# Will this change to a Trainium2 kernel pass its check?

The kernel runs 3 model parts in a row (unet, mamba780, pythia1b) on the 8 cores of one Trainium2 chip. It is written with Tile and Bass and kept as a source tree under src/, which a build step joins into one file. The check builds it, runs it in the instruction-level simulator with the race detector on, and compares the outputs with a reference. The source before the change passes.

## The change

~~~diff
--- a/src/mamba/layer.py
+++ b/src/mamba/layer.py
@@ -15,13 +15,16 @@
     gather(k.tc, [(a["ma.pays"][:, :, :].bitcast(WORDS), a["ma.pay"][:, :].bitcast(WORDS), "R p n -> S p R n", None)])
     prep.wrap(k)
     def fill(s, part):
-        if not part:
-            return mix.rest(k, s)
-        mix.squares(k, s)
-        rows.partial(k, s, 0, 4)
+        if part:
+            s.act.hold(k.nc.tensor)
+            rows.partial(k, s, 0, 4)
+        else:
+            mix.rest(k, s)
     tail.finish(k, fill)
 def more_rows(k, s, part):
-    rows.partial(k, s, *((4, 7), (7, 12))[part])
+    if not part:
+        mix.squares(k, s)
+    rows.partial(k, s, *((4, 6), (6, 12))[part])
 def exchange_rows(k):
     part, parts = (k.arena[n][:, :, :].bitcast(WORDS) for n in ("ma.part", "ma.parts"))
     scatter(k.tc, parts, part.rearrange("p s x -> p (s x)"), "R p (S x) -> S p R x", stream=ROWS)
--- a/src/mamba/mix.py
+++ b/src/mamba/mix.py
@@ -2,6 +2,7 @@
 from src.common.pe import group
 from src.common.pe import turn as turn_tiles
 from src.common.arena import F32
+from src.common.tables import LOGS, preload
 from src.mamba.config import HEADS, IN, POS, SEG, TAIL, VAL
 from src.mamba.plan import G_O, SQUARES
 ALU = mybir.AluOpType
@@ -67,6 +68,7 @@
             s.pe.done(wz, h)
         s.dve.hold(T, faded)
         made.append(heads(k, s, m, False))
+    preload(k, LOGS)
     for m in range(VAL):
         gate(k, s, m, *made[m], cols, gated[m])
     tensors = [a["ma." + n] for n in ("uc", "sg", "y", "y2", "yg", "vd", "fade", "link")]
--- a/src/mamba/project.py
+++ b/src/mamba/project.py
@@ -1,6 +1,7 @@
 from concourse import mybir
 from src.common.pe import group
 from src.common.tables import EXP, SILU, SOFTPLUS, preload
+from src.common.warm import busy
 from src.mamba import decay, mix, plan, prep
 from src.mamba.config import GET, HEADS, IN, POS, PUT, TAIL, TAPS, VAL
 ALU = mybir.AluOpType
@@ -115,6 +116,7 @@
         mix.turn(k, s, 2, soft)
         s.dve.hold(T, max(faded, *s.values))
         made = [mix.heads(k, s, m, True) for m in range(VAL)]
+        busy(k, s, 5)
         for m in range(VAL):
             mix.gate(k, s, m, made[-1][0], made[m][1], slice(POS - TAIL, POS), gated)
         s.dve.owns(up)
--- a/src/mamba/tail.py
+++ b/src/mamba/tail.py
@@ -2,7 +2,7 @@
 from src.common.arena import F32
 from src.common.norm import rsqrt_act
 from src.common.pe import group
-from src.common.tables import LOGS, SILU, preload
+from src.common.tables import SILU, preload
 from src.mamba.config import INNER, POS, TAIL, VAL
 ALU = mybir.AluOpType
 PART, SUM = 3, 4
@@ -31,13 +31,13 @@
     with k.sections.open("ma.finish") as s:
         preload(k, SILU)
         fill(s, 0)
-        preload(k, LOGS)
         s.pe.up(group(T, bank[:, 0:N], ((a["ident"][:, :], pays[:, r, 0:N]) for r in range(8))))
         s.dve.up(V.tensor_reduce(out=tot[:, :], in_=squares(pays[:, :, :]).rearrange("p r c -> p c r"), axis=mybir.AxisListType.X, op=ALU.add))
         s.dve.hold(nc.scalar)
         rsqrt_act(k, s, tot[:, :], tot[:, :], 1.0 / INNER)
         s.act.hold(V)
         s.pe.hold(V)
+        fill(s, 1)
         sums = bank[:, 0:N].rearrange("p (n t) -> p n t", t=TAIL)
         scale = tot[:, 0:TAIL].unsqueeze(1).to_broadcast([128, 12, TAIL])
         mid = a["ma.mid"]
@@ -47,7 +47,6 @@
         s.dve.chain(V)
         s.dve.up(V.tensor_copy(out=xp[:, 12:16, :], in_=xp[:, 0:4, :]))
         s.dve.done(xp)
-        fill(s, 1)
         s.pe.owns(a["ident"])
         s.dve.owns(mid, res)
         s.all_own(pays, tot, bank)
~~~

## Review

The diff moves mix.squares from fill to more_rows, changes the two rows.partial ranges of more_rows, and moves the fill(s, 1) call within tail.finish. This look opens src/mamba/tail.py, the file of that last hunk: which tiles, banks and waits stand around both places of fill(s, 1), and who calls with part 0 and 1?

~~~text
$ cat -n src/mamba/tail.py | sed -n '1,70p'
1	from concourse import mybir
2	from src.common.arena import F32
3	from src.common.norm import rsqrt_act
4	from src.common.pe import group
5	from src.common.tables import LOGS, SILU, preload
6	from src.mamba.config import INNER, POS, TAIL, VAL
7	ALU = mybir.AluOpType
8	PART, SUM = 3, 4
9	N = 12 * TAIL
10	def squares(pay):
11	    return pay.bitcast(F32)[..., N // 2 : N // 2 + TAIL]
12	def partial(k):
13	    nc, a = k.nc, k.arena
14	    T, V, y2, yg, wo, ones, pay = nc.tensor, nc.vector, a["ma.y2"], a["ma.yg"], a["ma.wo"], a["ones"], a["ma.pay"]
15	    bank, last = a.bank[PART], slice(POS - TAIL, POS)
16	    with k.sections.open("ma.partial") as s:
17	        tiles = range(VAL)
18	        group(T, bank[:, N : N + TAIL], ((ones[:, :], y2[:, m, last]) for m in tiles))
19	        for n in range(12):
20	            ins = group(T, bank[:, TAIL * n : TAIL * n + TAIL], ((wo[:, m, 128 * n : 128 * n + 128], yg[:, m, last]) for m in tiles))
21	        s.pe.hold(V, s.pe.up(ins))
22	        s.dve.up(V.tensor_copy(out=pay[:, 0:N], in_=bank[:, 0:N]))
23	        s.dve.up(V.tensor_copy(out=squares(pay[:, :]), in_=bank[:, N : N + TAIL]))
24	        s.dve.done(pay)
25	        s.pe.owns(y2, yg, wo, ones)
26	        s.all_own(bank)
27	def finish(k, fill):
28	    nc, a = k.nc, k.arena
29	    T, V, pays, tot, xp, res = nc.tensor, nc.vector, a["ma.pays"], a["ma.tot"], a["xp"], a["ma.res"]
30	    bank = a.bank[SUM]
31	    with k.sections.open("ma.finish") as s:
32	        preload(k, SILU)
33	        fill(s, 0)
34	        preload(k, LOGS)
35	        s.pe.up(group(T, bank[:, 0:N], ((a["ident"][:, :], pays[:, r, 0:N]) for r in range(8))))
36	        s.dve.up(V.tensor_reduce(out=tot[:, :], in_=squares(pays[:, :, :]).rearrange("p r c -> p c r"), axis=mybir.AxisListType.X, op=ALU.add))
37	        s.dve.hold(nc.scalar)
38	        rsqrt_act(k, s, tot[:, :], tot[:, :], 1.0 / INNER)
39	        s.act.hold(V)
40	        s.pe.hold(V)
41	        sums = bank[:, 0:N].rearrange("p (n t) -> p n t", t=TAIL)
42	        scale = tot[:, 0:TAIL].unsqueeze(1).to_broadcast([128, 12, TAIL])
43	        mid = a["ma.mid"]
44	        s.dve.up(V.tensor_tensor(out=mid[:, :, :], in0=sums, in1=scale, op=ALU.mult))
45	        s.dve.chain(V)
46	        s.dve.up(V.tensor_tensor(out=xp[:, 0:12, :], in0=mid[:, :, :], in1=res[:, :, :], op=ALU.add))
47	        s.dve.chain(V)
48	        s.dve.up(V.tensor_copy(out=xp[:, 12:16, :], in_=xp[:, 0:4, :]))
49	        s.dve.done(xp)
50	        fill(s, 1)
51	        s.pe.owns(a["ident"])
52	        s.dve.owns(mid, res)
53	        s.all_own(pays, tot, bank)
~~~

The diff calls mix.squares from more_rows and adds a preload of LOGS before the gate loop of src/mamba/mix.py. This look opens that file: what do rest, heads and gate read and write, on which engine, and which waits guard them?

~~~text
$ cat -n src/mamba/mix.py | sed -n '1,80p'
1	from concourse import mybir
2	from src.common.pe import group
3	from src.common.pe import turn as turn_tiles
4	from src.common.arena import F32
5	from src.mamba.config import HEADS, IN, POS, SEG, TAIL, VAL
6	from src.mamba.plan import G_O, SQUARES
7	ALU = mybir.AluOpType
8	ACT = mybir.ActivationFunctionType
9	TURN, LAST = (2, 3), 6
10	GATE, SUM, SQ = (0, 1), (6, 7, 2), 3
11	REST = POS - TAIL
12	def turn(k, s, m, soft):
13	    nc, a = k.nc, k.arena
14	    T, V, uc, vd, dt, half = nc.tensor, nc.vector, a["ma.uc"], a["ma.vd"], a["ma.dt"], a.half(TURN[m % 2])
15	    s.act.hold(T, soft[m])
16	    if m == 2:
17	        s.dve.hold(T, s.values[0])
18	    s.pe.hold(V, s.pe.up(turn_tiles(T, half, (uc[:, m, 128 * i : 128 * i + 128] for i in range(3)), a["ident"][:, :])))
19	    heads = lambda ap: ap.rearrange("p i (h e) -> p i h e", e=64)
20	    step = dt[:, :, 2 * m : 2 * m + 2].unsqueeze(3).to_broadcast([128, 3, 2, 64])
21	    src = half[:, 0:POS].rearrange("p (i c) -> p i c", i=3)
22	    s.values.append(s.dve.up(V.tensor_tensor(out=heads(vd[:, :, 128 * m : 128 * m + 128]), in0=heads(src), in1=step, op=ALU.mult)))
23	def spans(tail):
24	    return [(SEG[i + 1] - TAIL, SEG[i + 1]) if tail else (SEG[i], SEG[i + 1] - TAIL) for i in range(3)]
25	def fade(k, s, first, last, tail):
26	    a, V = k.arena, k.nc.vector
27	    for lo, hi in spans(tail):
28	        part = a["ma.fade"][:, first:last, lo:hi]
29	        n = s.dve.up(V.tensor_tensor(out=part, in0=part, in1=a["ma.link"][:, lo:hi].unsqueeze(1).to_broadcast([128, last - first, hi - lo]), op=ALU.mult))
30	    return n
31	def heads(k, s, m, tail):
32	    a, T = k.arena, k.nc.tensor
33	    bank, at = (a.bank[LAST], TAIL * m) if tail else (a.bank[SUM[m]], 0)
34	    for b in (0, 1):
35	        head = 2 * m + b
36	        for i, (lo, hi) in enumerate(spans(tail)):
37	            out = bank[64 * b : 64 * b + 64, at : at + TAIL] if tail else bank[64 * b : 64 * b + 64, 128 * i : REST]
38	            ins = T.matmul(out, lhsT=a["ma.vd"][:, i, 64 * head : 64 * head + 64], rhs=a["ma.fade"][:, head, lo:hi], start=i == 0, stop=i == 2)
39	    return s.pe.up(ins), bank[:, at : at + (TAIL if tail else REST)]
40	def gate(k, s, m, summed, sums, cols, gated):
41	    nc, a = k.nc, k.arena
42	    V, A = nc.vector, nc.scalar
43	    uc, sg, y, y2, yg, col = (a["ma." + n] for n in ("uc", "sg", "y", "y2", "yg", "col"))
44	    s.pe.hold(V, summed)
45	    s.dve.up(V.scalar_tensor_tensor(out=y2[:, m, cols], in0=uc[:, m, cols], scalar=a["ma.skip"][:, m : m + 1], in1=sums, op0=ALU.mult, op1=ALU.add))
46	    s.dve.chain(V)
47	    s.act.hold(V, gated)
48	    s.dve.hold(A, s.dve.up(V.tensor_tensor(out=y[:, m, cols], in0=y2[:, m, cols], in1=sg[:, m, cols], op=ALU.mult)))
49	    s.act.up(A.activation(out=y2[:, m, cols], in_=y[:, m, cols], func=ACT.Square))
50	    s.act.up(A.activation(out=yg[:, m, cols], in_=y[:, m, cols], func=ACT.Copy, scale=col[:, G_O + m : G_O + m + 1]))
51	def rest(k, s):
52	    nc, a = k.nc, k.arena
53	    T, A, V, h, wz, sg, R = nc.tensor, nc.scalar, nc.vector, a["ma.h"], a["ma.wz"], a["ma.sg"], a["ma.R"]
54	    scaled, gated, made, cols = [], [], [], slice(0, REST)
55	    def project(m):
56	        if m >= 2:
57	            s.dve.hold(T, scaled[m - 2])
58	        out = a.bank[GATE[m % 2]][:, 0:REST]
59	        s.pe.hold(V, s.pe.up(group(T, out, ((wz[:, c, 128 * m : 128 * m + 128], h[:, c, cols]) for c in range(IN)))))
60	        scaled.append(s.dve.up(V.tensor_tensor(out=sg[:, m, cols], in0=out, in1=R[:, cols], op=ALU.mult)))
61	        s.dve.hold(A, scaled[m])
62	        gated.append(s.act.up(A.activation(out=sg[:, m, cols], in_=sg[:, m, cols], func=ACT.Silu)))
63	    for m in range(VAL):
64	        faded = fade(k, s, 2 * m, 2 * m + 2, False)
65	        project(m)
66	        if m == VAL - 1:
67	            s.pe.done(wz, h)
68	        s.dve.hold(T, faded)
69	        made.append(heads(k, s, m, False))
70	    for m in range(VAL):
71	        gate(k, s, m, *made[m], cols, gated[m])
72	    tensors = [a["ma." + n] for n in ("uc", "sg", "y", "y2", "yg", "vd", "fade", "link")]
73	    s.act.owns(a["ma.col"])
74	    s.dve.owns(R, a["ma.skip"])
75	    for line in (s.pe, s.act, s.dve):
76	        line.owns(*tensors[0:5], *(a.bank[b] for b in SUM))
77	    s.pe.owns(*tensors[5:7], *(a.bank[b] for b in GATE))
78	    s.dve.owns(*tensors[6:8], *(a.bank[b] for b in GATE))
79	def squares(k, s):
80	    a, T, V, acc = k.arena, k.nc.tensor, k.nc.vector, k.arena.bank[SQ]
~~~

In tail.py fill(s, 1) moves from after xp to between s.pe.hold(V) on line 40 and the multiply on line 44. In mix.py gate has Square write y2 on the scalar engine (line 49). This look reads squares from line 79: which tiles, bank and waits does it use?

~~~text
$ cat -n src/mamba/mix.py | sed -n '79,120p'
79	def squares(k, s):
80	    a, T, V, acc = k.arena, k.nc.tensor, k.nc.vector, k.arena.bank[SQ]
81	    s.act.hold(T)
82	    for i in range(3):
83	        ins = group(T, acc[:, i : i + 1], ((a["ma.y2"][:, m, 128 * i : 128 * i + 128], a["ones"][:, 0:1]) for m in range(VAL)))
84	    s.pe.hold(V, s.pe.up(ins))
85	    out = a["ma.part"][:, :, :].bitcast(F32)[:, :, SQUARES // 2 : SQUARES // 2 + 3]
86	    s.dve.up(V.tensor_copy(out=out, in_=acc[:, 0:3].unsqueeze(1).to_broadcast([128, 8, 3])))
87	    s.pe.owns(a["ma.y2"], a["ones"], acc)
88	    s.dve.owns(a["ma.part"], acc)
~~~

The diff gives rows.partial the ranges 0 to 4, 4 to 6 and 6 to 12, in another order against mix.squares. This look opens src/mamba/rows.py: which banks and payload columns do the ranges use, and which waits do they carry?

~~~text
$ cat -n src/mamba/rows.py | sed -n '1,60p'
1	import concourse.bass as bass
2	from concourse import mybir
3	from src.common.arena import F32
4	from src.common.norm import rsqrt
5	from src.common.pe import group
6	from src.mamba.config import EPS, GROUP, INNER, VAL
7	from src.mamba.plan import SQUARES
8	ALU = mybir.AluOpType
9	BANKS = (5, 7)
10	def partial(k, s, first, last):
11	    nc, a = k.nc, k.arena
12	    T, A, yg, wo, part = nc.tensor, nc.scalar, a["ma.yg"], a["ma.wo"], a["ma.part"]
13	    freed = s.rows
14	    for n in range(first, last):
15	        at, (i, n) = len(freed), divmod(n, 4)
16	        bank = a.bank[BANKS[at % 2]]
17	        if at >= 2:
18	            s.act.hold(T, freed[at - 2])
19	        terms = ((yg[:, m, 128 * i : 128 * i + 128], wo[:, m, 384 * n : 384 * n + 384]) for m in range(VAL))
20	        s.pe.hold(A, s.pe.up(group(T, bank[:, 0:384], terms)))
21	        out = part[:, 2 * n : 2 * n + 2, GROUP * i : GROUP * i + GROUP]
22	        freed.append(s.act.up(A.copy(out=out, in_=bank[:, 0:384].rearrange("p (s c) -> p s c", c=GROUP))))
23	        s.act.owns(bank)
24	        s.pe.owns(bank)
25	    s.pe.owns(yg, wo)
26	    s.act.owns(part)
27	def finish(k, s, pid):
28	    nc, a = k.nc, k.arena
29	    V, tot, parts, half, total = nc.vector, a["ma.rms"], a["ma.parts"], a["ma.half"], a["ma.total"]
30	    up = s.dve.up
31	    squares = parts[:, :, :].bitcast(F32)[:, :, SQUARES // 2 : SQUARES // 2 + 3].rearrange("p r c -> p c r")
32	    up(V.tensor_reduce(out=tot[:, :], in_=squares, axis=mybir.AxisListType.X, op=ALU.add))
33	    s.dve.hold(nc.gpsimd)
34	    rsqrt(k, s, tot[:, :], tot[:, :], EPS, 1.0 / INNER)
35	    up(V.tensor_tensor(out=half[:, :, :], in0=parts[:, 0:4, 0:SQUARES], in1=parts[:, 4:8, 0:SQUARES], op=ALU.add))
36	    s.dve.chain(V)
37	    up(V.tensor_tensor(out=half[:, 0:2, :], in0=half[:, 0:2, :], in1=half[:, 2:4, :], op=ALU.add))
38	    s.dve.chain(V)
39	    up(V.tensor_tensor(out=total[:, :], in0=half[:, 0, :], in1=half[:, 1, :], op=ALU.add))
40	    s.dve.chain(V)
41	    s.pool.hold(V)
42	    for i in range(3):
43	        y0 = a[f"y0.{i}"]
44	        up(V.scalar_tensor_tensor(
45	            out=a[f"ma.y1s{i}"][:, :], in0=total[:, GROUP * i : GROUP * i + GROUP], scalar=tot[:, i : i + 1], in1=y0[:, bass.ds(pid * GROUP, GROUP)], op0=ALU.mult, op1=ALU.add))
46	        s.dve.done(a[f"ma.y1s{i}"])
47	        s.dve.owns(y0)
48	    s.dve.owns(tot, parts, half, total)
49	    s.pool.owns(tot)
~~~

The diff rewrites fill and more_rows in src/mamba/layer.py. This look reads that file: what is called in more_rows part 0 and part 1?

~~~text
$ cat -n src/mamba/layer.py | sed -n '1,60p'
1	from concourse import mybir
2	from src.common.exchange import gather, scatter
3	from src.mamba import mix, prep, project, rows, setup, tail
4	from src.mamba.config import CH, GROUP
5	WORDS = mybir.dt.int32
6	ROWS = "rows"
7	def enter(k):
8	    prep.run(k)
9	    setup.blank(k)
10	def body(k):
11	    project.run(k)
12	def share(k):
13	    a = k.arena
14	    tail.partial(k)
15	    gather(k.tc, [(a["ma.pays"][:, :, :].bitcast(WORDS), a["ma.pay"][:, :].bitcast(WORDS), "R p n -> S p R n", None)])
16	    prep.wrap(k)
17	    def fill(s, part):
18	        if not part:
19	            return mix.rest(k, s)
20	        mix.squares(k, s)
21	        rows.partial(k, s, 0, 4)
22	    tail.finish(k, fill)
23	def more_rows(k, s, part):
24	    rows.partial(k, s, *((4, 7), (7, 12))[part])
25	def exchange_rows(k):
26	    part, parts = (k.arena[n][:, :, :].bitcast(WORDS) for n in ("ma.part", "ma.parts"))
27	    scatter(k.tc, parts, part.rearrange("p s x -> p (s x)"), "R p (S x) -> S p R x", stream=ROWS)
28	def finish_rows(k, s):
29	    rows.finish(k, s, k.vpid)
30	def last(k):
31	    a = k.arena
32	    def part(i):
33	        rows = a[f"ma.y1.{i}"]
34	        return rows[:, :], a[f"ma.y1s{i}"][:, :], lambda r: rows[:, GROUP * r : GROUP * r + GROUP]
35	    return [part(i) for i in range(3)]
36	def store(k, outs):
37	    a, q = k.arena, k.nc.sync
38	    rows = lambda i, cols: outs[1][128 * i : 128 * i + 128, cols]
39	    with k.tc.If(k.pid == 0):
40	        for i in range(3):
41	            q.dma_start(out=rows(i, slice(0, GROUP)), in_=a[f"ma.y1s{i}"][:, :])
42	        for i in range(3):
43	            q.dma_start(out=rows(i, slice(GROUP, CH)), in_=a[f"ma.y1.{i}"][:, GROUP:CH])
~~~

squares reads ma.y2, ones and bank 3 and writes ma.part; rows.partial uses banks 5 and 7. Hazards named: bytes of ma.y2 after ma.finish, bank 3 in the new section, a missing wait there, bank 7 shared with mix.SUM, and waits blocked by the earlier fill(s, 1). Where is more_rows called, and where are ma.y2 and ma.part placed?

~~~text
$ grep -rnE 'more_rows|exchange_rows|finish_rows|more\(|y2\b|"ma\.part|\.rows\b|busy\(|def preload|bank\[3\]|ma\.yg' src
src/mamba/mix.py:43:    uc, sg, y, y2, yg, col = (a["ma." + n] for n in ("uc", "sg", "y", "y2", "yg", "col"))
src/mamba/mix.py:45:    s.dve.up(V.scalar_tensor_tensor(out=y2[:, m, cols], in0=uc[:, m, cols], scalar=a["ma.skip"][:, m : m + 1], in1=sums, op0=ALU.mult, op1=ALU.add))
src/mamba/mix.py:48:    s.dve.hold(A, s.dve.up(V.tensor_tensor(out=y[:, m, cols], in0=y2[:, m, cols], in1=sg[:, m, cols], op=ALU.mult)))
src/mamba/mix.py:49:    s.act.up(A.activation(out=y2[:, m, cols], in_=y[:, m, cols], func=ACT.Square))
src/mamba/mix.py:72:    tensors = [a["ma." + n] for n in ("uc", "sg", "y", "y2", "yg", "vd", "fade", "link")]
src/mamba/mix.py:83:        ins = group(T, acc[:, i : i + 1], ((a["ma.y2"][:, m, 128 * i : 128 * i + 128], a["ones"][:, 0:1]) for m in range(VAL)))
src/mamba/mix.py:85:    out = a["ma.part"][:, :, :].bitcast(F32)[:, :, SQUARES // 2 : SQUARES // 2 + 3]
src/mamba/mix.py:87:    s.pe.owns(a["ma.y2"], a["ones"], acc)
src/mamba/mix.py:88:    s.dve.owns(a["ma.part"], acc)
src/mamba/tail.py:14:    T, V, y2, yg, wo, ones, pay = nc.tensor, nc.vector, a["ma.y2"], a["ma.yg"], a["ma.wo"], a["ones"], a["ma.pay"]
src/mamba/tail.py:16:    with k.sections.open("ma.partial") as s:
src/mamba/tail.py:18:        group(T, bank[:, N : N + TAIL], ((ones[:, :], y2[:, m, last]) for m in tiles))
src/mamba/tail.py:25:        s.pe.owns(y2, yg, wo, ones)
src/mamba/layer.py:23:def more_rows(k, s, part):
src/mamba/layer.py:25:def exchange_rows(k):
src/mamba/layer.py:26:    part, parts = (k.arena[n][:, :, :].bitcast(WORDS) for n in ("ma.part", "ma.parts"))
src/mamba/layer.py:28:def finish_rows(k, s):
src/mamba/project.py:104:        convolve_pe(1, a.bank[3])
src/mamba/project.py:125:        s.all_own(acc, uc, sg, fade, *(a["ma." + n] for n in ("dt", "dta", "d3", "dg", "nrun", "R3", "r3", "vd", "y", "y2", "yg")), *a.bank)
src/mamba/setup.py:8:    columns.turn(k, "ma.columns", a["ma.rows"], ROWS, a["ma.col"], bank)
src/mamba/rows.py:12:    T, A, yg, wo, part = nc.tensor, nc.scalar, a["ma.yg"], a["ma.wo"], a["ma.part"]
src/mamba/rows.py:13:    freed = s.rows
src/mamba/rows.py:29:    V, tot, parts, half, total = nc.vector, a["ma.rms"], a["ma.parts"], a["ma.half"], a["ma.total"]
src/mamba/plan.py:13:        ("ma.rows", [ROWS, 128], BF16), ("ma.col", [128, ROWS], F32), ("ma.head", [1, 18], BF16), ("ma.per", [128, 18], F32), ("ma.skip", [128, 3], F32), ("ma.na", [128, 6], F32),
src/mamba/plan.py:19:    at = a.pack("u", at, ("ma.fade", [128, 6, 768], BF16), ("ma.y", [128, VAL, POS], BF16), ("ma.y2", [128, VAL, POS], BF16), ("ma.yg", [128, VAL, POS], BF16))
src/mamba/plan.py:27:    a.pack("u", 32768, ("ma.part", [128, 8, SQUARES + 6], BF16), *((f"ma.y1s{i}", [128, 192], BF16) for i in range(3)))
src/mamba/plan.py:29:    a.pack("w2", 0, ("ma.parts", [128, 8, SQUARES + 6], BF16))
src/mamba/load.py:6:    rows, head = a["ma.rows"], a["ma.head"]
src/mamba/prep.py:33:        busy(k, s, 14)
src/pythia/setup.py:19:    columns.turn(k, "py.columns", a["py.rows"], ROWS, a["py.col"], bank)
src/pythia/plan.py:19:        ("py.rows", [ROWS, 128], BF16), ("py.col", [128, ROWS], F32), ("py.turn", [128, 2], BF16), ("py.bq", [128, PART], F32),
src/pythia/load.py:4:    rows, turn = k.arena["py.rows"], k.arena["py.turn"]
src/schedule.py:76:    pythia.enter(k, lambda s, part: mamba.more_rows(k, s, part))
src/schedule.py:77:    mamba.exchange_rows(k)
src/schedule.py:81:    pythia.attention(k, lambda s: mamba.finish_rows(k, s))
src/common/warm.py:3:        busy(k, s, count, bank)
src/common/warm.py:4:def busy(k, s, count, bank=7):
src/common/tables.py:3:def preload(k, name):
src/common/order.py:28:        self.rows, self.values, self.sums = [], [], []
src/unet/norm.py:110:            every, half = a[f"un.rows{i}"], a.half((2 * i + j) % 4)
(47 lines in all)
~~~

src/schedule.py line 76 passes more_rows into pythia.enter, and src/mamba/plan.py line 19 packs ma.y2 in region u, line 27 ma.part in u at 32768. This look reads plan.py from the top: what bytes do ma.y2, ma.yg and ma.part take, and which tensors lie over them?

~~~text
$ cat -n src/mamba/plan.py | sed -n '1,40p'
1	from src.common.arena import BF16, F32
2	from src.mamba.config import GROUP, IN, MINE, POS, VAL
3	ROWS = 35
4	SQUARES = 3 * GROUP
5	G_A, G_O, TAP = 0, 12, 15
6	def tap(m, j):
7	    return TAP + 3 * j + m if m < VAL else TAP + 12 + 2 * j + m - VAL
8	def weights(a):
9	    a.pack("w1", 0, ("ma.wu", [128, IN, MINE + 256], BF16), ("ma.wz", [128, IN, MINE], BF16), ("ma.h", [128, IN, POS], BF16))
10	    a.pack("w2", 0, ("ma.wdt", [128, IN, 6], BF16), ("ma.wo", [128, VAL, 1536], BF16))
11	    a.pack(
12	        "vec", 2560,
13	        ("ma.rows", [ROWS, 128], BF16), ("ma.col", [128, ROWS], F32), ("ma.head", [1, 18], BF16), ("ma.per", [128, 18], F32), ("ma.skip", [128, 3], F32), ("ma.na", [128, 6], F32),
14	    )
15	def place(a):
16	    at = a.pack("u", 32768, ("ma.junk", [128, 1280], BF16), ("ma.dg", [128, 3, 128], F32), ("ma.R", [128, POS], F32), ("ma.x", [128, 2, POS], F32))
17	    at = a.pack("u", at, ("ma.acc", [128, VAL, POS], F32), ("ma.diag", [128, 8, 128], BF16), ("ma.up", [128, 2, POS + 4], BF16))
18	    at = a.pack("u", at, ("ma.uc", [128, VAL + 2, POS], BF16), ("ma.sg", [128, VAL, POS], BF16), ("ma.vd", [128, 3, MINE], BF16), ("ma.link", [128, 768], BF16))
19	    at = a.pack("u", at, ("ma.fade", [128, 6, 768], BF16), ("ma.y", [128, VAL, POS], BF16), ("ma.y2", [128, VAL, POS], BF16), ("ma.yg", [128, VAL, POS], BF16))
20	    a.pack(
21	        "u", at,
22	        ("ma.R3", [96, POS], BF16), ("ma.r3", [128, 3, 96], BF16), ("ma.dtb", [128, 6], F32),
23	        ("ma.ss", [128, 3, 3], F32), ("ma.rs", [128, 3], F32), ("ma.dt", [128, 3, 6], F32), ("ma.dta", [128, 3, 6], F32), ("ma.d3", [128, 3, 18], BF16), ("ma.nrun", [128, 3, 6], F32),
24	        ("ma.res", [128, 12, 24], BF16), ("ma.mid", [128, 12, 24], F32), ("ma.tot", [128, 24], F32), ("ma.rms", [128, 3], F32), ("xp", [128, 16, 24], BF16),
25	        ("ma.pay", [128, 336], BF16), ("ma.pays", [128, 8, 336], BF16),
26	    )
27	    a.pack("u", 32768, ("ma.part", [128, 8, SQUARES + 6], BF16), *((f"ma.y1s{i}", [128, 192], BF16) for i in range(3)))
28	    a.pack("u", 32768, ("ma.half", [128, 4, 576], BF16), ("ma.total", [128, 576], F32))
29	    a.pack("w2", 0, ("ma.parts", [128, 8, SQUARES + 6], BF16))
30	    a.pack("u", 32768 + 2560 + 1536 + 1536 + 3072 + 4608 + 2048 + 1568, *((f"ma.y1.{i}", [128, 1536], BF16) for i in range(3)))
~~~

The same line 76 of src/schedule.py hands more_rows to pythia.enter as a function of s and part. This look greps src/pythia for enter, fill and sections, with the packs and banks of that side: in which section do parts 0 and 1 run?

~~~text
$ grep -rnE 'def |fill\(|more\(|sections\.open|pack\(|bank\[|a\.half|BANK|a\.bank|preload' src/pythia
src/pythia/norm.py:4:from src.common.tables import LOGS, preload
src/pythia/norm.py:9:def run(k, fill):
src/pythia/norm.py:13:    bank = a.bank[SUMS]
src/pythia/norm.py:16:    with k.sections.open("py.norm") as s:
src/pythia/norm.py:17:        preload(k, LOGS)
src/pythia/norm.py:19:        s.pe.hold(V, s.pe.up(group(T, bank[:, 0:B], ((ones[:, :], xp[:, t, :]) for t in range(IN)))))
src/pythia/norm.py:20:        fill(s, 0)
src/pythia/norm.py:21:        up(V.tensor_scalar_mul(mean[:, :], bank[:, 0:B], 1.0 / CH))
src/pythia/norm.py:27:        s.pe.hold(A, s.pe.up(group(T, bank[:, B : 2 * B], ((ones[:, :], x2[:, t % 12, :]) for t in range(IN)))))
src/pythia/norm.py:28:        rsqrt_act(k, s, var[:, :], bank[:, B : 2 * B], 1.0 / CH)
src/pythia/norm.py:30:        fill(s, 1)
src/pythia/norm.py:45:def residual(k):
src/pythia/norm.py:49:    with k.sections.open("py.residual") as s:
src/pythia/layer.py:2:def enter(k, fill):
src/pythia/layer.py:4:def project(k):
src/pythia/layer.py:7:def attention(k, aside):
src/pythia/layer.py:9:def outputs(k):
src/pythia/layer.py:11:def last(k):
src/pythia/layer.py:14:def store(k, outs):
src/pythia/mlp.py:9:def hidden(k, s, part):
src/pythia/mlp.py:12:    bank = a.bank[HID]
src/pythia/mlp.py:14:        ins = group(T, bank[:, B * n : B * n + B], ((w[:, t, 128 * n : 128 * n + 128], hm[:, t, :]) for t in range(IN)))
src/pythia/mlp.py:21:        s.dve.up(V.tensor_tensor(out=pre[:, :, :], in0=bank[:, 0 : UP * B].rearrange("p (n b) -> p n b", b=B), in1=bias, op=ALU.add))
src/pythia/mlp.py:28:def outputs(k):
src/pythia/mlp.py:31:    bank = a.bank[OUT]
src/pythia/mlp.py:32:    with k.sections.open("py.outputs") as s:
src/pythia/mlp.py:37:                T.matmul(bank[:, B * n : B * n + B], lhsT=w, rhs=hid[:, t, :], start=n == t == 0, stop=False, skip_group_check=True)
src/pythia/mlp.py:41:                ins = T.matmul(bank[:, B * n : B * n + B], lhsT=wo[:, t, 128 * n : 128 * n + 128], rhs=mix[:, t, :], start=False, stop=last, skip_group_check=True)
src/pythia/mlp.py:43:        s.act.up(A.copy(out=part[:, :, :].rearrange("p n b -> p (n b)"), in_=bank[:, 0 : IN * B]))
src/pythia/setup.py:7:def receive(k):
src/pythia/setup.py:8:    with k.sections.open("py.receive") as s:
src/pythia/setup.py:11:def blank(k):
src/pythia/setup.py:12:    with k.sections.open("py.blank") as s:
src/pythia/setup.py:17:def vectors(k, bank):
src/pythia/setup.py:22:    with k.sections.open("py.rope") as s:
src/pythia/setup.py:33:def turn_keys(k, part):
src/pythia/setup.py:36:    with k.sections.open(f"py.keys{part}") as s:
src/pythia/setup.py:38:            g, half = 3 * part + n, a.half(bank)
src/pythia/setup.py:46:            line.owns(a.bank[bank])
src/pythia/setup.py:47:        s.pe.owns(raw, a["ident"], *(a.bank[b] for b in KEYS))
(90 lines in all)
~~~

src/common/order.py line 28 sets s.rows to an empty list with values and sums. The new order rests on hold, up, done, owns and chain. This look reads that file: what does s.act.hold(T) wait for in a fresh section, and what do owns and section close order across sections?

~~~text
$ cat -n src/common/order.py | sed -n '1,80p'
1	from contextlib import contextmanager
2	SETS = 6
3	LINES = ("pe", "act", "dve", "pool", "aux")
4	def views(tensors):
5	    return [t[:] for t in {t.name: t for t in tensors}.values()]
6	class Count:
7	    def __init__(self, tc, name):
8	        self.sem, self.n, self.tensors, self.early = tc.alloc_semaphore(name), 0, [], {}
9	    def up(self, ins, by=1):
10	        ins.then_inc(self.sem, by)
11	        self.n += by
12	        return self.n
13	    def hold(self, engine, n=None):
14	        n = self.n if n is None else n
15	        if n > 0:
16	            engine.wait_ge(self.sem, n)
17	    def owns(self, *tensors):
18	        self.tensors += tensors
19	    def done(self, *tensors):
20	        self.early.setdefault(self.n, []).extend(tensors)
21	    def chain(self, engine):
22	        self.hold(engine)
23	class Section:
24	    def __init__(self, counts):
25	        for c in counts:
26	            c.n, c.tensors, c.early = 0, [], {}
27	        self.pe, self.act, self.dve, self.pool, self.aux = counts
28	        self.rows, self.values, self.sums = [], [], []
29	    def all_own(self, *tensors):
30	        for c in (self.pe, self.act, self.dve, self.pool, self.aux):
31	            if c.n:
32	                c.owns(*tensors)
33	class Sections:
34	    def __init__(self, tc):
35	        self.tc, self.turn = tc, 0
36	        self.sets = [[Count(tc, f"{line}{i}") for line in LINES] for i in range(SETS)]
37	    @contextmanager
38	    def open(self, name):
39	        counts = self.sets[self.turn % SETS]
40	        self.turn += 1
41	        done, s, nc = {}, Section(counts), self.tc.nc
42	        with self.tc.tile_critical(name=name, done=done):
43	            yield s
44	            for c, engine in zip(counts, (nc.tensor, nc.scalar, nc.vector, nc.gpsimd)):
45	                if c.n in c.early and c.tensors:
46	                    c.hold(engine)
47	                    c.up(engine.nop())
48	            for c in counts:
49	                for n, tensors in sorted({**c.early, **({c.n: c.early.get(c.n, []) + c.tensors} if c.n else {})}.items()):
50	                    done[(c.sem, n)] = views(tensors)
~~~

order.py showed that each section restarts counts and ends with done entries per semaphore and count, each listing tensors; the grep showed fill(s, 0) and fill(s, 1) at lines 20 and 30 of src/pythia/norm.py inside py.norm. This look reads that function: which bank is SUMS, and what do the three engines wait for around both calls?

~~~text
$ cat -n src/pythia/norm.py | sed -n '1,46p'
1	from concourse import mybir
2	from src.common.norm import rsqrt_act
3	from src.common.pe import group
4	from src.common.tables import LOGS, preload
5	from src.pythia.config import B, CH, IN
6	from src.pythia.plan import at
7	ALU = mybir.AluOpType
8	SUMS = 6
9	def run(k, fill):
10	    nc, a = k.nc, k.arena
11	    T, A, V, P, xp, ones, col = nc.tensor, nc.scalar, nc.vector, nc.gpsimd, a["xp"], a["ones"], a["py.col"]
12	    x2, mean, var, c, cm, ha, hm, xb = (a["py." + n] for n in ("x2", "mean", "var", "c", "cm", "ha", "hm", "xb"))
13	    bank = a.bank[SUMS]
14	    over = lambda n: col[:, at(n)[0] : at(n)[1]].unsqueeze(2).to_broadcast([128, IN, B])
15	    each = lambda t: t[:, :].unsqueeze(1).to_broadcast([128, IN, B])
16	    with k.sections.open("py.norm") as s:
17	        preload(k, LOGS)
18	        up = s.dve.up
19	        s.pe.hold(V, s.pe.up(group(T, bank[:, 0:B], ((ones[:, :], xp[:, t, :]) for t in range(IN)))))
20	        fill(s, 0)
21	        up(V.tensor_scalar_mul(mean[:, :], bank[:, 0:B], 1.0 / CH))
22	        s.dve.chain(V)
23	        up(V.tensor_tensor(out=c[:, :, :], in0=xp[:, :, :], in1=each(mean), op=ALU.subtract))
24	        s.dve.chain(V)
25	        up(V.tensor_tensor(out=x2[:, :, :], in0=c[:, 0:12, :], in1=c[:, 0:12, :], op=ALU.mult))
26	        s.dve.hold(T)
27	        s.pe.hold(A, s.pe.up(group(T, bank[:, B : 2 * B], ((ones[:, :], x2[:, t % 12, :]) for t in range(IN)))))
28	        rsqrt_act(k, s, var[:, :], bank[:, B : 2 * B], 1.0 / CH)
29	        scaled = s.act.n
30	        fill(s, 1)
31	        s.dve.hold(P)
32	        s.pool.up(P.tensor_tensor(out=cm[:, :, :], in0=c[:, :, :], in1=over("g_m"), op=ALU.mult))
33	        up(V.tensor_tensor(out=xb[:, :, :], in0=c[:, :, :], in1=over("g_a"), op=ALU.mult))
34	        for e, line, t, n, out in ((V, s.dve, xb, "b_a", ha), (P, s.pool, cm, "b_m", hm)):
35	            line.chain(e)
36	            s.act.hold(e, scaled)
37	            line.up(e.tensor_tensor(out=t[:, :, :], in0=t[:, :, :], in1=each(var), op=ALU.mult))
38	            line.chain(e)
39	            line.up(e.tensor_tensor(out=out[:, :, :], in0=t[:, :, :], in1=over(n), op=ALU.add))
40	            line.done(out)
41	        s.pe.owns(xp, x2, ones, bank)
42	        s.act.owns(var, bank)
43	        s.pool.owns(col, c, cm, var)
44	        s.dve.owns(xp, x2, mean, var, c, xb, col, bank)
45	def residual(k):
46	    nc, a = k.nc, k.arena
~~~

src/common/warm.py line 4 gives busy bank 7 by default, and the diff calls busy(k, s, 5) in src/mamba/project.py between heads and gate. This look reads that section of project.py: does another access of bank 7 stand open there, and does gate use counts that busy could shift?

~~~text
$ cat -n src/mamba/project.py | sed -n '66,126p'
66	                ins = T.matmul(out, lhsT=uc[:, PUT, 128 * i : 128 * i + 128], rhs=uc[:, GET, 128 * i : POS], start=True, stop=True)
67	            s.pe.hold(A, s.pe.up(ins))
68	            s.act.up(A.copy(out=link[:, 0:384], in_=b0[:, 0:384]))
69	            s.act.up(A.copy(out=link[:, 384:768], in_=b1[:, 0:384]))
70	            return s.act.n
71	        def spread(m):
72	            for head in (2 * m, 2 * m + 1):
73	                decay.spread(k, s, head, ready, spent)
74	        turned = {}
75	        preload(k, SOFTPLUS)
76	        projected = decay.project(k, s)
77	        matmuls(wu, 128 * PUT)
78	        keep = prep.scale(k, s)
79	        ready = decay.steps(k, s, projected)
80	        preload(k, EXP)
81	        summed = decay.sums(k, s, ready)
82	        matmuls(wu, 128 * GET)
83	        keep()
84	        scale(x[:, 0, :])
85	        ready = decay.turn(k, s, summed)
86	        spread(0)
87	        convolve(PUT, True)
88	        scale(x[:, 1, :])
89	        matmuls(wu, 0)
90	        convolve(GET, True)
91	        spread(1)
92	        matmuls(wu, 128)
93	        convolve(0)
94	        spread(2)
95	        matmuls(wu, 256)
96	        s.pe.done(wu)
97	        scale(up[:, 0, 3 : 3 + POS])
98	        scale(up[:, 1, 3 : 3 + POS])
99	        preload(k, SILU)
100	        soften(PUT)
101	        soften(GET)
102	        soften_gates = gates()
103	        linked = links()
104	        convolve_pe(1, a.bank[3])
105	        soften(0)
106	        soften(1)
107	        s.act.hold(T, linked)
108	        convolve_pe(2, a.bank[5])
109	        mix.turn(k, s, 0, soft)
110	        soften(2)
111	        mix.turn(k, s, 1, soft)
112	        gated = soften_gates()
113	        s.act.hold(V, linked)
114	        faded = mix.fade(k, s, 0, HEADS, True)
115	        mix.turn(k, s, 2, soft)
116	        s.dve.hold(T, max(faded, *s.values))
117	        made = [mix.heads(k, s, m, True) for m in range(VAL)]
118	        for m in range(VAL):
119	            mix.gate(k, s, m, made[-1][0], made[m][1], slice(POS - TAIL, POS), gated)
120	        s.dve.owns(up)
121	        s.pe.owns(diag, up, wz, h, a["ma.wdt"], a["ones"], a["ones32"], a["upto"], a["eye"], a["sel"], a["mask"], a["ident"])
122	        s.act.owns(col)
123	        s.dve.owns(a["ma.na"], a["ma.per"], a["ma.rs"], a["ma.skip"], a["eye"], R, x, link, col)
124	        s.act.owns(link)
125	        s.all_own(acc, uc, sg, fade, *(a["ma." + n] for n in ("dt", "dta", "d3", "dg", "nrun", "R3", "r3", "vd", "y", "y2", "yg")), *a.bank)
~~~

norm.py keeps scaled for the var waits, puts SUMS on bank 6, not 3, and ends with owns on the pe, act, pool and dve counts; project.py lines 104 to 117 issue PE work before gate, whose summed count made[-1][0] is fixed before busy. Still open: which py tiles used beside squares, such as py.x2 and py.c, lie in region u over ma.y2?

~~~text
$ grep -rnE '\("py\.|"u",|\bcount\b|def preload|ma\.junk|\("ma\.up|\bpack\(self' src
src/mamba/plan.py:16:    at = a.pack("u", 32768, ("ma.junk", [128, 1280], BF16), ("ma.dg", [128, 3, 128], F32), ("ma.R", [128, POS], F32), ("ma.x", [128, 2, POS], F32))
src/mamba/plan.py:17:    at = a.pack("u", at, ("ma.acc", [128, VAL, POS], F32), ("ma.diag", [128, 8, 128], BF16), ("ma.up", [128, 2, POS + 4], BF16))
src/mamba/plan.py:18:    at = a.pack("u", at, ("ma.uc", [128, VAL + 2, POS], BF16), ("ma.sg", [128, VAL, POS], BF16), ("ma.vd", [128, 3, MINE], BF16), ("ma.link", [128, 768], BF16))
src/mamba/plan.py:19:    at = a.pack("u", at, ("ma.fade", [128, 6, 768], BF16), ("ma.y", [128, VAL, POS], BF16), ("ma.y2", [128, VAL, POS], BF16), ("ma.yg", [128, VAL, POS], BF16))
src/mamba/plan.py:21:        "u", at,
src/mamba/plan.py:27:    a.pack("u", 32768, ("ma.part", [128, 8, SQUARES + 6], BF16), *((f"ma.y1s{i}", [128, 192], BF16) for i in range(3)))
src/mamba/plan.py:28:    a.pack("u", 32768, ("ma.half", [128, 4, 576], BF16), ("ma.total", [128, 576], F32))
src/mamba/plan.py:30:    a.pack("u", 32768 + 2560 + 1536 + 1536 + 3072 + 4608 + 2048 + 1568, *((f"ma.y1.{i}", [128, 1536], BF16) for i in range(3)))
src/pythia/norm.py:16:    with k.sections.open("py.norm") as s:
src/pythia/norm.py:49:    with k.sections.open("py.residual") as s:
src/pythia/mlp.py:32:    with k.sections.open("py.outputs") as s:
src/pythia/setup.py:8:    with k.sections.open("py.receive") as s:
src/pythia/setup.py:12:    with k.sections.open("py.blank") as s:
src/pythia/setup.py:22:    with k.sections.open("py.rope") as s:
src/pythia/plan.py:12:    a.pack("w3", 0, *((f"py.{n}", [128, IN, HEAD], BF16) for n in ("wq", "wk", "wv")), ("py.wo", [128, PART, 2048], BF16))
src/pythia/plan.py:13:    a.pack("kv", 0, ("py.keys", [128, PART, B, PAST], BF16), ("py.v", [128, B, HEAD], BF16))
src/pythia/plan.py:15:    a.pack("u", 0, ("py.wup", [128, IN, 1024], BF16))
src/pythia/plan.py:19:        ("py.rows", [ROWS, 128], BF16), ("py.col", [128, ROWS], F32), ("py.turn", [128, 2], BF16), ("py.bq", [128, PART], F32),
src/pythia/plan.py:24:        "u", 59456,
src/pythia/plan.py:25:        ("py.x2", [128, 12, B], BF16), ("py.mean", [128, B], F32), ("py.var", [128, B], F32), ("py.c", [128, IN, B], F32), ("py.cm", [128, IN, B], F32),
src/pythia/plan.py:26:        ("py.ha", [128, IN, B], BF16), ("py.hm", [128, IN, B], BF16), ("py.q", small, BF16), ("py.k", small, BF16), ("py.vn", small, F32), ("py.kq", small, F32),
src/pythia/plan.py:27:        ("py.sT", [128, B], F32), ("py.nm", [B, 1], F32), ("py.tot", [B, 1], F32), ("py.e", [B, PAST + 1], F32), ("py.p", [B, PAST + 1], BF16),
src/pythia/plan.py:28:        ("py.pT", [128, B], BF16), ("py.dg", [B, B], BF16), ("py.t", small, F32), ("py.mix", small, BF16), ("py.pre", [128, UP, B], F32), ("py.hid", [128, UP, B], BF16),
src/pythia/plan.py:29:        ("py.xb", [128, IN, B], F32), ("py.part", [128, IN, B], BF16), ("py.y", [128, IN, B], BF16),
src/pythia/plan.py:31:    a.pack("u", 43232, ("py.all", [128, 8, IN * B], BF16))
src/pythia/plan.py:32:    a.pack("kv", 0, ("py.rowsout", [B, 2048], BF16))
src/pythia/finish.py:12:    with k.sections.open("py.finish") as s:
src/pythia/attend.py:14:    with k.sections.open("py.attend") as s:
src/pythia/load.py:9:    k.stream.group("py.vec", todo)
src/pythia/load.py:12:    k.stream.load("py.raw", [(raw, raw[:, :, :], ins["pythia1b_k_past"][at : at + B // 2, 0, :, :].rearrange("b s e -> s b e"))])
src/pythia/load.py:15:    k.stream.load("py.v", [(v, v[:, :, :], ins["pythia1b_v_past"][:, 0, :, :].rearrange("b s e -> s b e"))])
src/pythia/load.py:21:        k.stream.load("py." + n, [(w, w[:, :, :], tiles(n))])
src/pythia/load.py:24:    k.stream.load("py.wup", [(w, w[:, :, :], ins["pythia1b_w_up"][:, :].rearrange("(t p) n -> p t n", p=128))])
src/pythia/load.py:27:    k.stream.load("py.wdown", [(w, w[:, :, :], rows[:, DOWN[part] : DOWN[part + 1], :])])
src/pythia/qkv.py:11:    with k.sections.open("py.qkv") as s:
src/common/warm.py:1:def warm(k, name, count, bank=7):
src/common/warm.py:3:        busy(k, s, count, bank)
src/common/warm.py:4:def busy(k, s, count, bank=7):
src/common/warm.py:6:    for _ in range(count):
src/common/arena.py:15:    ("u", 88448),
(56 lines in all)
~~~

The last look put the py pack at 59456 in region u and showed of busy only its signature with bank 7 and the loop line 6. Memory of ma.y2 comes out likely clear. Open are the operands of busy and the readers of bank 7 in project.py. What does the check say of the changed kernel?

## Verdict

1. The change moves squares to py.norm, ahead of row tiles 4 and 5 in part 0; tile 6 moves from part 0 to part 1, and tiles 0 to 3 now precede the multiply of tail.py:44. 2. Square writes ma.y2 (mix.py:49). Formerly s.act.hold(T) in squares ordered that in ma.finish; mix.py:75-76 makes PE, ACT and DVE own y2 and yg, as before the change, and py.norm now reads both. The added hold in fill keeps yg and bank 7 (gate's read at mix.py:45) ordered before rows.partial. 3. Bytes: from 49696, adding uc 3840, sg 2304, vd 2304, link 1536, fade 9216 and y 2304 puts y2 at 71200. The py pack begins at 59456; with at most 128 past positions (likely, as keys load by position on partitions) its tiles likely end below that. ma.y1 is 49696 plus 3 x 3072 = 58912, below y2. 4. Banks: py.norm sums in bank 6, squares use 3, rows 5 and 7. 5. Waits: in py.norm the act count is still 0 at squares, so s.act.hold(T) emits no wait (order.py:15); DVE waits for PE; no cycle. norm.py:29 takes scaled before fill(s, 1). In ma.finish both holds on DVE stand before the fill, and tiles 0 to 3 touch neither bank 4 nor tot. 6. LOGS is requested after the last Silu in ACT order. 7. Open: the body of busy past its loop line and any pending reader of bank 7 in project.py were not read; made[-1][0] is an earlier count, so gate does not depend on busy. That risk weighs most and likely holds.

Forecast: passes.

## The check

~~~text
tile_stack_unet_mamba780_pythia1b.py: 45 modules, 1957 lines
Relative error of output 0 in the simulator: 3.826e-03
Relative error of output 1 in the simulator: 5.786e-03
Relative error of output 2 in the simulator: 6.755e-03
1 passed
~~~

## What the pass rests on

The check passed, so the open point about busy and bank 7 did not fire, though only the loop line of busy's body was read. The hold in fill is the one wait that the change adds in place of the one that squares carried away. Does the kernel fail when only that hold is taken out?

The hold of the tensor engine on the act count in fill, in src/mamba/layer.py, guards ma.yg: mix.py:50 writes it on the scalar engine in ma.finish, and rows.py:19 reads it as the left operand on the tensor engine. Before the change the hold in squares (mix.py:81) stood ahead of these tiles. Without it the first two row tiles carry no act wait at all (rows.py:17 begins with the third), so the tensor engine can read yg while it is still being written, and can refill bank 7 before gate has read it.

~~~diff
--- a/src/mamba/layer.py
+++ b/src/mamba/layer.py
@@ -16,7 +16,6 @@
     prep.wrap(k)
     def fill(s, part):
         if part:
-            s.act.hold(k.nc.tensor)
             rows.partial(k, s, 0, 4)
         else:
             mix.rest(k, s)
~~~

The simulator run should fail on ma.yg or bank 7: likely a data race between the scalar engine's write of yg in gate and the tensor engine's matmul in rows.partial, otherwise a read of unwritten yg bytes.

~~~text
tile_stack_unet_mamba780_pythia1b.py: 45 modules, 1956 lines
E   concourse.bass_interp.WorkerRaceCondition: Worker process crashed during simulation: 1 (exit code 1), 2 (exit code 1), 3 (exit code 1), 4 (exit code 1), 5 (exit code 1), 6 (exit code 1), 7 (exit code 1), 8 (exit code 1)
E   Worker 1 raised bass_rust.RaceCondition: Single-core race (core 0)
E   READ(timed_kernel/ma_yg_229) without proper synchronization with prior op WRITE(timed_kernel/ma_yg_229) which is Activation instruction #113, but this READ is only synchronized with Activation instructions through #108.
E   Prior Instruction I-2635 : ACT Activation out=[dt.bfloat16@timed_kernel/ma_yg_229_set:[[1152, 128], [1, 360]]] in=[dt.bfloat16@timed_kernel/ma_y_227_set:[[1152, 128], [1, 360]], 0, dt.float32@timed_kernel/ma_col_210_set+12:[[35, 128], [1, 1]], 0] func=ActivationFunctionType.Copy  update:S[act3]++1 layer=timed_kernel
E   Current Instruction I-2667 :  PE Matmult wait:S[pe1]>=14 out=[dt.float32@bank5_set:[[512, 128], [1, 384]]] in=[dt.bfloat16@timed_kernel/ma_wo_208_set:[[4608, 128], [1, 384]], dt.bfloat16@timed_kernel/ma_yg_229_set:[[1152, 128], [1, 128]]] start_tensor_calc=True stop_tensor_calc=False tile_size=(128, 128) tile_position=(0, 0)  layer=timed_kernel
E   Prior WRITE AP: PhysicalAccessPattern(ap=[[1152, 128], [1, 360]], offset=0, dtype=dt.bfloat16, dynamic_ap_info=None, memref='timed_kernel/ma_yg_229', memsetref='timed_kernel/ma_yg_229_set', shape_register=None, bass_ap=None)
E   Current READ AP: PhysicalAccessPattern(ap=[[1152, 128], [1, 128]], offset=0, dtype=dt.bfloat16, dynamic_ap_info=None, memref='timed_kernel/ma_yg_229', memsetref='timed_kernel/ma_yg_229_set', shape_register=None, bass_ap=None)
E   Shadow view of prior WRITE:1825
E   Shadow view of current READ:1858
E   Prior Instruction Traceback:
E     File "test_sim_stack_unet_mamba780_pythia1b.py", line 1161, in test_tile_stack_unet_mamba780_pythia1b
E       _rtest()
E     File "test_sim_stack_unet_mamba780_pythia1b.py", line 867, in test_tile_stack_unet_mamba780_pythia1b
E       _ret = tile_stack_unet_mamba780_pythia1b_kernel(tc, ins, outs)
E     File "src/main.py:16, in tile_stack_unet_mamba780_pythia1b_kernel
E       schedule__run(tc, ins, outs)
E     File "src/schedule.py:70, in schedule__run
E       mamba_layer__share(k)
E     File "src/mamba/layer.py:22, in mamba_layer__share
E       mamba_tail__finish(k, fill)
E     File "src/mamba/tail.py:33, in mamba_tail__finish
E       fill(s, 0)
E     File "src/mamba/layer.py:21, in fill
E       mamba_mix__rest(k, s)
E     File "src/mamba/mix.py:73, in mamba_mix__rest
E       mamba_mix__gate(k, s, m, *made[m], cols, gated[m])
E     File "src/mamba/mix.py:51, in mamba_mix__gate
E       s.act.up(A.activation(out=yg[:, m, cols], in_=y[:, m, cols], func=mamba_mix__ACT.Copy, scale=col[:, mamba_plan__G_O + m : mamba_plan__G_O + m + 1]))
E   Current Instruction Traceback:
E     File "test_sim_stack_unet_mamba780_pythia1b.py", line 1161, in test_tile_stack_unet_mamba780_pythia1b
E       _rtest()
E     File "test_sim_stack_unet_mamba780_pythia1b.py", line 867, in test_tile_stack_unet_mamba780_pythia1b
E       _ret = tile_stack_unet_mamba780_pythia1b_kernel(tc, ins, outs)
E     File "src/main.py:16, in tile_stack_unet_mamba780_pythia1b_kernel
E       schedule__run(tc, ins, outs)
E     File "src/schedule.py:70, in schedule__run
E       mamba_layer__share(k)
E     File "src/mamba/layer.py:22, in mamba_layer__share
E       mamba_tail__finish(k, fill)
E     File "src/mamba/tail.py:40, in mamba_tail__finish
...
E     File "src/common/pe.py:4, in common_pe__group
E       ins = T.matmul(out, lhsT=lhs, rhs=rhs, start=first and n == 0, stop=last and n == len(terms) - 1)
E   caused by RuntimeError: in instruction I-2667: OpDebugInfo(OpDebugInfoData { op_name: None, tensorizer_id: None, filename: Some("tile_stack_unet_mamba780_pythia1b.py"), lineno: Some(270), bass_funcname: Some("common_pe__group"), kernel_name: Some("test_tile_stack_unet_mamba780_pythia1b:timed_kernel"), 
E   (The other workers' errors are in this exception's `raised`, and on stderr.)
1 failed
~~~

## Why

In ma.finish, gate in src/mamba/mix.py writes ma.yg on the scalar engine, and rows.partial reads it in matmuls on the tensor engine. Before the change, the act hold at the head of squares stood between them; with squares moved to py.norm, the hold added to fill in src/mamba/layer.py takes its place. The changed kernel passed. With that hold alone removed, worker 1 raised RaceCondition: the matmul read ma.yg while synchronized with Activation instructions only through #108, and the write was #113. The runs do not isolate what makes the squares in py.norm, the busy call or the moved LOGS preload safe. In these runs, row tiles in ma.finish held where a tensor-engine wait on the act count stood between gate's writes of ma.yg and their first matmul, and raced where it was removed.

Read before the verdict: src/mamba/tail.py:1-70, src/mamba/mix.py:1-80, src/mamba/mix.py:79-120, src/mamba/rows.py:1-60, src/mamba/layer.py:1-60, src/mamba/plan.py:1-40, src/common/order.py:1-80, src/pythia/norm.py:1-46, src/mamba/project.py:66-126.
